# Will this change to a Trainium2 kernel pass its check?

The kernel runs 3 model parts in a row (switch, bloom560, glmedge) on the 8 cores of one Trainium2 chip. It is written with Tile and Bass and kept as a source tree under src/, which a build step joins into one file. The check builds it, runs it in the instruction-level simulator with the race detector on, and compares the outputs with a reference. The source before the change passes.

## The change

~~~diff
--- a/src/bloom560/front.py
+++ b/src/bloom560/front.py
@@ -1,6 +1,6 @@
 from src.bloom560.config import EPS, KIN
 from src.common.arena import BF
-from src.common.kernel import ACTF, ALU, CORES
+from src.common.kernel import ACTF, ALU
 def norm(k, first, rest):
     nc, a, v, s, dve, act = k.nc, k.a, k.nc.vector, k.nc.scalar, k.dve, k.act
     first[0].wait(v, first[1])
@@ -20,10 +20,4 @@
         k.pe.wait(eng, k.pe(last))
         out = a.z2t[:, :, 3 * i : 3 * i + 3, :].rearrange("p c k j -> p k c j")
         counter(copy(out, zt.rearrange("p (k c j) -> p k c j", k=3, c=2)))
-def gather(k):
-    a = k.a
-    with k.tc.collective(replica_groups=CORES, shared_outs=[a.zall2_0[:], a.zall2_1[:]], sems=2) as cc:
-        incs = [cc.remote_dma_broadcast_einops(out[:], a.z2t[:, c, :, :], remote_sem=cc.sems[c], repeat="R p k t -> S p R k t") for c, out in enumerate((a.zall2_0, a.zall2_1))]
-        for c, out in enumerate((a.zall2_0, a.zall2_1)):
-            cc.wait_inc(cc.sems[c], incs[c], acquire=[out[:]])
 
--- a/src/bloom560/prepare.py
+++ b/src/bloom560/prepare.py
@@ -8,13 +8,12 @@
         tick = k.pool(g.memset(tile[:], 0.0))
     return tick
 def pad(k):
-    a, g = k.a, k.nc.gpsimd
-    for tile in (a.qa2, a.ka2, a.qb2, a.kb2):
-        tick = k.pool(g.memset(tile[:], 0.0))
-    k.pool.wait(g, tick)
-    k.pool.wait(g, k.pool(g.memset(a.ka2[64:66, :], 1.0)))
-    g.memset(a.kb2[0:2, :], 1.0)
-    return k.pool(g.memset(a.v2[:, :, :, 64:65], 1.0))
+    a, v = k.a, k.nc.vector
+    for tile, rows in ((a.qa2, slice(64, 128)), (a.qb2, slice(0, 64)), (a.ka2, slice(64, 128)), (a.kb2, slice(0, 64))):
+        tick = k.dve(v.memset(tile[rows, :], 0.0))
+    k.dve.wait(v, tick)
+    v.memset(a.ka2[64:66, :], 1.0)
+    k.dve(v.memset(a.kb2[0:2, :], 1.0))
 def alongside(k):
     a, g, v, s, pool, dve, act = k.a, k.nc.gpsimd, k.nc.vector, k.nc.scalar, k.pool, k.dve, k.act
     ints = a.alibi2[:, 1, :].bitcast(a.counti.dtype)
@@ -36,10 +35,14 @@
     cast = dve(v.tensor_copy(a.bm2f[:], a.bm2[:]))
     dve.wait(s, cast)
     dve.wait(v, cast)
-    for t in range(KIN):
-        act.wait(v, act(s.activation(a.wqkv2[:, t, :, :], a.wraw2[:, :, t, :], ACTF.Copy, scale=a.ga2f[:, t : t + 1])))
-        out = a.wqkv2[0:43, t, :, :]
-        dve(v.scalar_tensor_tensor(out, a.wext2[0:43, :, t, :], a.gx2f[0:43, t : t + 1], out, op0=ALU.mult, op1=ALU.add))
+    scaled = None
+    for t in range(KIN + 1):
+        if scaled is not None:
+            act.wait(v, scaled)
+            out = a.wqkv2[0:43, t - 1, :, :]
+            dve(v.scalar_tensor_tensor(out, a.wext2[0:43, :, t - 1, :], a.gx2f[0:43, t - 1 : t], out, op0=ALU.mult, op1=ALU.add))
+        if t < KIN:
+            scaled = act(s.activation(a.wqkv2[:, t, :, :], a.wraw2[:, :, t, :], ACTF.Copy, scale=a.ga2f[:, t : t + 1]))
         yield
 def biases(k):
     nc, a, v, pe, dve = k.nc, k.a, k.nc.vector, k.pe, k.dve
--- a/src/bloom560/sections.py
+++ b/src/bloom560/sections.py
@@ -10,9 +10,10 @@
         k, "bloom_norm",
         pe="ps comb back_in ident z2 vrows wraw2 ba2 wext2 bx2",
         act="ps y0b mv2 z2t",
-        dve="ps y0b st2 mv2 z2 z2t cols bias2",
+        dve="ps y0b st2 mv2 z2 z2t cols bias2 qa2 qb2 ka2 kb2",
     ):
         prepare.biases(k)
+        prepare.pad(k)
         front.norm(k, *combine.combine(k))
 def attend(k):
     with section(
@@ -20,15 +21,14 @@
         pe="ps ident wqkv2 zall2_0 zall2_1 vt2 qa2 qb2 ka2 kb2 cc2 future pt2 v2 nat2",
         act="ps bias2 qa2 ka2 vt2 v2 slr2 pt2",
         dve="ps bias2 qb2 kb2 qa2 alibi2 negm2 slr2 cc2 rec2 nat2 mix2",
-        pool="qa2 ka2 qb2 kb2 v2 strip3 odd3",
+        pool="v2 strip3 odd3",
     ):
-        padded = prepare.pad(k)
+        ones = k.pool(k.nc.gpsimd.memset(k.a.v2[:, :, :, 64:65], 1.0))
         glm_front.constants(k)
         load.load_up(k, (7,))
         load.load_row_biases(k)
         load.load_down(k, range(2, 7))
-        for engine in (k.nc.scalar, k.nc.vector, k.nc.tensor):
-            k.pool.wait(engine, padded)
+        k.pool.wait(k.nc.scalar, ones)
         attention.attention(k, lambda c, free: qkv.project(k, c, free))
 def feed(k):
     nc = k.nc
--- a/src/common/exchange.py
+++ b/src/common/exchange.py
@@ -1,18 +1,39 @@
+from concourse import mybir
+from concourse.replica_groups import get_cc_xor_peer_info
 from src.common.arena import BF
 from src.common.kernel import CORES
-def exchange(k, out, in_, **pattern):
-    with k.tc.collective(replica_groups=CORES, shared_outs=[out], sems=1) as cc:
-        inc = cc.remote_dma_broadcast_einops(out, in_, remote_sem=cc.sems[0], **pattern)
-        cc.wait_inc(cc.sems[0], inc, acquire=[out])
-def to_outputs(k, i, tile):
-    nc, n = k.nc, tile.shape[1]
-    every, own, out = nc.dram_tensor(f"y{i}_all", [8, 128, n], BF), nc.dram_tensor(f"y{i}_own", [128, n], BF), k.outs[i]
-    nc.sync.dma_start(out=own[:, :], in_=tile[:])
-    exchange(k, every[:, :, :], own[:, :], repeat="R p f -> S R p f", strict_dest=False)
-    if i < 2:
-        nc.sync.dma_start(out=out[:, :].rearrange("(b r j) f -> r b j f", b=4, r=8), in_=every[:, :, :].rearrange("r (b j) f -> r b j f", b=4))
-        return
-    for n in range(4):
-        cols = out[:, 512 * n : 512 * n + 512].rearrange("p (s f) -> p s f", f=64)
-        nc.sync.dma_start(out=cols, in_=every[:, :, 64 * n : 64 * n + 64].rearrange("s p f -> p s f"))
+def exchange(k, parts, **pattern):
+    with k.tc.collective(replica_groups=CORES, shared_outs=[out for out, _ in parts], sems=len(parts)) as cc:
+        incs = [cc.remote_dma_broadcast_einops(out, in_, remote_sem=sem, **pattern) for (out, in_), sem in zip(parts, cc.sems)]
+        for (out, _), sem, inc in zip(parts, cc.sems, incs):
+            cc.wait_inc(sem, inc, acquire=[out])
+def to_rank0(k, tile, store):
+    tc, nc, n = k.tc, k.nc, tile.shape[1]
+    every = nc.dram_tensor(f"{tile.display_name}_all", [8, 128, n], BF)
+    with tc.collective(replica_groups=CORES, shared_outs=[every[:, :, :]], sems=1, stream="outputs") as cc:
+        for arm in tc.SwitchCoreId([mybir.EngineType.Pool, mybir.EngineType.SP], n=128):
+            rank = arm.logical % 8
+            if rank:
+                peer = get_cc_xor_peer_info(arm.logical, rank, node_id_4=arm.node_id_4)
+                route = dict(pid=peer.peer_pid, routing_id=peer.peer_routing_id, dma_engine_mask=peer.peer_dma_mask)
+                cc.remote_dma(every[rank, :, :], tile[:], remote_sem=cc.sems[0], **route)
+                continue
+            cc.wait_entry_barrier(synchronizes=[])
+            masks = [get_cc_xor_peer_info(arm.logical ^ r, r, node_id_4=arm.node_id_4).peer_dma_mask for r in range(1, 8)]
+            cc.wait_inc(cc.sems[0], sum(mask.bit_count() for mask in masks), acquire=[every[:, :, :]])
+            store(0, tile[:])
+            for r in range(1, 8):
+                store(r, every[r, :, :])
+def store_rows(k, out):
+    rows = out[:, :].rearrange("(b r j) f -> r b j f", b=4, r=8)
+    def store(rank, source):
+        if rank:
+            k.nc.sync.dma_start(out=rows[rank, :, :, :], in_=source.rearrange("(b j) f -> b j f", b=4))
+            return
+        for b in range(4):
+            k.nc.sync.dma_start(out=rows[0, b, :, :], in_=source[32 * b : 32 * b + 32, :])
+    return store
+def store_columns(k, out):
+    cols = out[:, :].rearrange("p (n s f) -> s p n f", n=4, s=8)
+    return lambda rank, source: k.nc.sync.dma_start(out=cols[rank, :, :, :], in_=source.rearrange("p (n f) -> p n f", n=4))
 
--- a/src/common/kernel.py
+++ b/src/common/kernel.py
@@ -11,8 +11,11 @@
         self.pe, self.act = Counter(tc, "pe", nc.tensor), Counter(tc, "act", nc.scalar)
         self.dve, self.pool = Counter(tc, "dve", nc.vector), Counter(tc, "pool", nc.gpsimd)
         self.stream = Stream(tc)
-        self.pid, self.pid_g, self.pid_s = nc.vector.partition_id(), nc.gpsimd.partition_id(), nc.sync.partition_id()
-        self.half, self.half_g, self.half_s = self.pid % 2, self.pid_g % 2, self.pid_s % 2
+        self.pid = nc.vector.partition_id()
+        self.half = self.pid % 2
+    def find_index(self):
+        self.pid_s = self.nc.sync.partition_id()
+        self.half_s = self.pid_s % 2
 def src(ap, offset, *dims):
     return bass.AP(ap, offset, [list(d) for d in dims])
 def chain(nc, out, pairs):
--- a/src/glmedge/mlp.py
+++ b/src/glmedge/mlp.py
@@ -1,4 +1,4 @@
-from src.common.kernel import ACTF, ALU, CORES
+from src.common.kernel import ACTF, ALU
 from src.glmedge.config import FT, KT
 BANKS = (0, 1, 2, 7)
 def fold(k, loaded):
@@ -46,13 +46,6 @@
         pe.wait(eng, pe(last))
         out = (a.part3_1 if n // 2 else a.part3_0)[:, :, 64 * (n % 2) : 64 * (n % 2) + 64]
         c(copy(out, a.bank(BANKS[n]).rearrange("p (s f) -> p s f", s=8)))
-def scatter(k):
-    a = k.a
-    outs, ins = (a.parts3_0, a.parts3_1), (a.part3_0, a.part3_1)
-    with k.tc.collective(replica_groups=CORES, shared_outs=[out[:] for out in outs], sems=2) as cc:
-        incs = [cc.remote_dma_broadcast_einops(out[:], part[:], remote_sem=cc.sems[i], rearrange="R p S f -> S p R f") for i, (out, part) in enumerate(zip(outs, ins))]
-        for i, out in enumerate(outs):
-            cc.wait_inc(cc.sems[i], incs[i], acquire=[out[:]])
 def add_up(k):
     nc, a, pe = k.nc, k.a, k.pe
     for i, (parts, eng, c, copy) in enumerate(((a.parts3_0, nc.scalar, k.act, nc.scalar.copy), (a.parts3_1, nc.vector, k.dve, nc.vector.tensor_copy))):
--- a/src/schedule.py
+++ b/src/schedule.py
@@ -1,28 +1,27 @@
-from src.bloom560 import front as bloom_front
 from src.bloom560 import sections as bloom
-from src.common.exchange import exchange, to_outputs
-from src.glmedge import mlp as glm_mlp
+from src.common.exchange import exchange, store_columns, store_rows, to_rank0
 from src.glmedge import sections as glm
 from src.switch import sections as switch
-ROWS = "R (S j) a f -> S (R j) a f"
+HEADS, ROWS = "R p S t -> S p R t", "R (S j) a f -> S (R j) a f"
 def run(k):
     a = k.a
-    switch.attend(k)
-    exchange(k, a.got1[:], a.mix1[:], rearrange="R p S t -> S p R t")
-    switch.dispatch(k)
-    exchange(k, a.sent_in[:], a.sent[:], rearrange=ROWS, sizes=dict(j=16))
-    switch.expert(k)
-    exchange(k, a.back_in[:], a.back[:], rearrange=ROWS, sizes=dict(j=16))
-    bloom.begin(k)
-    bloom_front.gather(k)
-    bloom.attend(k)
-    exchange(k, a.got2[:], a.mix2[:], rearrange="R p S t -> S p R t")
-    to_outputs(k, 0, a.y0b)
-    bloom.feed(k)
-    exchange(k, a.x4[:], a.x4own[:], repeat="R p k m -> S p R k m")
-    glm.feed(k)
-    glm_mlp.scatter(k)
-    to_outputs(k, 1, a.y1b)
-    glm.finish(k)
-    to_outputs(k, 2, a.y2b)
+    with k.tc.manual_schedule():
+        switch.attend(k)
+        exchange(k, [(a.got1[:], a.mix1[:])], rearrange=HEADS)
+        switch.dispatch(k)
+        exchange(k, [(a.sent_in[:], a.sent[:])], rearrange=ROWS, sizes=dict(j=16))
+        switch.expert(k)
+        exchange(k, [(a.back_in[:], a.back[:])], rearrange=ROWS, sizes=dict(j=16))
+        bloom.begin(k)
+        exchange(k, [(out[:], a.z2t[:, c, :, :]) for c, out in enumerate((a.zall2_0, a.zall2_1))], repeat="R p k t -> S p R k t")
+        to_rank0(k, a.y0b, store_rows(k, k.outs[0]))
+        bloom.attend(k)
+        exchange(k, [(a.got2[:], a.mix2[:])], rearrange=HEADS)
+        bloom.feed(k)
+        exchange(k, [(a.x4[:], a.x4own[:])], repeat="R p k m -> S p R k m")
+        to_rank0(k, a.y1b, store_rows(k, k.outs[1]))
+        glm.feed(k)
+        exchange(k, [(a.parts3_0[:], a.part3_0[:]), (a.parts3_1[:], a.part3_1[:])], rearrange="R p S f -> S p R f")
+        glm.finish(k)
+        to_rank0(k, a.y2b, store_columns(k, k.outs[2]))
 
--- a/src/switch/experts.py
+++ b/src/switch/experts.py
@@ -31,8 +31,8 @@
         if m >= 2:
             dve.wait(s, ticks[m - 2])
         k.act.wait(v, k.act(s.activation(a.relu1[:, m % 2, :], out[:, 0:SLOTS], ACTF.Relu)))
+        ticks.append(dve(v.tensor_tensor(a.hid1[:, m, 0:SLOTS], a.relu1[:, m % 2, :], out[:, 256 : 256 + SLOTS], op=ALU.mult)))
         next(aside, None)
-        ticks.append(dve(v.tensor_tensor(a.hid1[:, m, 0:SLOTS], a.relu1[:, m % 2, :], out[:, 256 : 256 + SLOTS], op=ALU.mult)))
     return ticks
 def down(k, hid, zeros):
     nc, a, pe = k.nc, k.a, k.pe
--- a/src/switch/front.py
+++ b/src/switch/front.py
@@ -2,7 +2,7 @@
 from src.common.kernel import ACTF, ALU
 from src.common.norm import mean_square
 from src.switch.config import D, EPS, KT
-ON_ACT = (1, 2, 4, 5, 7)
+ON_ACT = (1, 3, 4, 5, 7)
 def load_x(k, half):
     x = k.ins["switch_x"][512 * half : 512 * half + 512, :].rearrange("(p i) f -> p i f", i=4)
     ticket = k.stream.load(k.a.x1all, k.a.x1all[:, 4 * half : 4 * half + 4, :], x)
@@ -18,7 +18,8 @@
     tick = pe(last)
     eng, c, copy = (nc.scalar, k.act, nc.scalar.copy) if i in ON_ACT else (nc.vector, k.dve, nc.vector.tensor_copy)
     pe.wait(eng, tick)
-    ready[i] = c, c(copy(a.h1t[:, :, 128 * i : 128 * i + 128], turned.rearrange("p (k t) -> p k t", k=KT)))
+    at = 512 * (i // 4) + i % 4
+    ready[i] = c, c(copy(a.h1t[:, :, at : 512 * (i // 4) + 512 : 4], turned.rearrange("p (k t) -> p k t", k=KT)))
 def square(k, got, i, last):
     nc, a = k.nc, k.a
     eng, c, junk = (nc.scalar, k.act, a.junk_s) if i % 2 else (nc.vector, k.dve, a.junk_v)
@@ -39,7 +40,8 @@
     for i in range(4):
         for term in (a.r1h, a.r1l):
             row = term[:, 4 * half + i : 4 * half + i + 1].broadcast_to([128, 128])
-            last = nc.tensor.matmul(a.bank(half)[:, i::4], row, a.ident[:], start=term is a.r1h, stop=term is a.r1l)
+            last = nc.tensor.matmul(a.bank(half)[:, 128 * i : 128 * i + 128], row, a.ident[:], start=term is a.r1h, stop=term is a.r1l)
     k.pe.wait(s, k.pe(last))
-    return act(s.copy(a.rb1[:, 512 * half : 512 * half + 512], a.bank(half))), r1
+    out = a.rb1[:, 512 * half : 512 * half + 512].rearrange("p (t i) -> p i t", i=4)
+    return act(s.copy(out, a.bank(half).rearrange("p (i t) -> p i t", i=4))), r1
 
--- a/src/switch/qkv.py
+++ b/src/switch/qkv.py
@@ -24,9 +24,8 @@
     dve.wait(nc.tensor, folded[0])
     k.act.wait(nc.tensor, folded[1])
     ready[4 + n][0].wait(nc.tensor, ready[4 + n][1])
-    natural = lambda bank: bank.rearrange("p (t i) -> p i t", i=4)
-    key = pe(chain(nc, natural(a.bank(2 + n)), ((a.w_qkv[:, t, 1, :], a.h1t[:, t, cols]) for t in range(KT))))
-    query = pe(chain(nc, natural(a.bank(4 + n)), ((a.w_qkv[:, t, 0, :], a.h1t[:, t, cols]) for t in range(KT))))
+    key = pe(chain(nc, a.bank(2 + n), ((a.w_qkv[:, t, 1, :], a.h1t[:, t, cols]) for t in range(KT))))
+    query = pe(chain(nc, a.bank(4 + n), ((a.w_qkv[:, t, 0, :], a.h1t[:, t, cols]) for t in range(KT))))
     k.act.wait(v, rb)
     pe.wait(v, key)
     kt = dve(v.tensor_tensor(a.k1[:, cols], a.bank(2 + n), a.rb1[:, cols], op=ALU.mult))
@@ -46,7 +45,7 @@
     free[0].wait(nc.tensor, free[1])
     out = a.bank(6 + n)
     for i in range(4):
-        tok = slice(512 * n + 128 * i, 512 * n + 128 * i + 128)
+        tok = slice(512 * n + i, 512 * n + 512, 4)
         last = chain(nc, out[:, 128 * i : 128 * i + 128], ((a.h1t[:, t, tok], a.w_qkv[:, t, 2, :]) for t in range(KT)))
     pe.wait(s, pe(last))
     k.pool.wait(s, ones)
--- a/src/switch/route.py
+++ b/src/switch/route.py
@@ -35,9 +35,9 @@
     k.dve.wait(nc.tensor, read)
     k.pe.wait(v, k.pe(nc.tensor.matmul(a.bank(6)[:, 17:18], a.blocks[:], a.nrowb[:, 0:1], start=True, stop=True)))
     return k.dve(v.tensor_copy(a.nrow[:, 1:2], a.bank(6)[:, 17:18]))
-def sender(k):
+def sender(k, read):
     a, g = k.a, k.nc.gpsimd
-    k.dve.wait(g, k.dve.n)
+    k.dve.wait(g, read)
     k.pool.wait(g, k.pool(g.tensor_copy(a.gownf[:], a.gown[:])))
     for c in range(8):
         cols, rank = slice(16 * c, 16 * c + 16), a.rank[:, c : c + 1]
--- a/src/switch/sections.py
+++ b/src/switch/sections.py
@@ -24,6 +24,7 @@
         got_w = qkv.load_w(k, (1, 0))
         got_x |= front.load_x(k, 1)
         got_w |= qkv.load_w(k, (2,))
+        k.find_index()
         got_g, got_b = route.load_gates(k), load.load_bias(k)
         got_m = columns.direct(k, a.gm1, "switch_g_m", 6)
         load.load_out_projection(k)
@@ -59,10 +60,10 @@
         v1 = qkv.project_v(k, 1, folded_v, r1, ones, ready[7])
         read = route.read_counts(k, route.count(k, masked, v0))
         started = route.starts(k, read)
+        route.sender(k, read)
+        route.receiver(k, started)
         ready = [(k.dve, read), (k.act, v1), (k.pool, late)]
         attention.attention(k, {"ready": ready, "zeros": zeros, "bias": got_b})
-        route.sender(k)
-        route.receiver(k, started)
 def dispatch(k):
     a = k.a
     with section(
~~~

## Review

The change moves the padding of the bloom query and key tiles, the route sender and receiver and the output gather. Which sections, engines and waits do the switch sections declare around attend and dispatch, where route.sender and route.receiver now run earlier?

~~~text
$ cat -n src/switch/sections.py | sed -n '1,80p'
1	from src.bloom560 import load as bloom_load
2	from src.bloom560 import prepare
3	from src.common import columns, constants
4	from src.common.norm import LN_EXP
5	from src.common.order import section
6	from src.switch import attention, experts, front, load, outproj, qkv, route
7	def attend(k):
8	    nc, a = k.nc, k.a
9	    with section(
10	        k, "switch_attention",
11	        pe="ps ident x1all h1t r1h r1l w_qkv mown mexp mall ones below blocks nrowb qa1 qb1 k1 p1 pt1 v1 nat1 flip",
12	        act="ps x1all junk_s r1 rb1 h1t w_qkv w_raw ga1f v1 s1 negm1 p1 pt1",
13	        dve="ps ga1 gm1 ga1f gm1f x1all junk_v r1 rb1 h1t w_qkv w_raw k1 qa1 qb1 gown gall mown mall mine mexp rank nrow nrowb cnt row16 "
14	        "counti bias_a bias_b s1 negm1 pt1 rec1 nat1 mix1",
15	        pool=constants.ALL + " r1 r1h r1l v1 mix1 qa1 qb1 rank sel pos16 selg gown gownf row16 nrow val compact count",
16	    ):
17	        nc.scalar.preload_act_table_set(LN_EXP)
18	        early, late = constants.build(k)
19	        ones = k.pool(nc.gpsimd.memset(a.v1[:, :, :, 64:65], 1.0))
20	        for tile in (a.qa1, a.qb1, a.mix1):
21	            zeros = k.pool(nc.gpsimd.memset(tile[:], 0.0))
22	        got_x = front.load_x(k, 0)
23	        got_c = columns.direct(k, a.ga1, "switch_g_a", 6)
24	        got_w = qkv.load_w(k, (1, 0))
25	        got_x |= front.load_x(k, 1)
26	        got_w |= qkv.load_w(k, (2,))
27	        got_g, got_b = route.load_gates(k), load.load_bias(k)
28	        got_m = columns.direct(k, a.gm1, "switch_g_m", 6)
29	        load.load_out_projection(k)
30	        load.load_own_tokens(k)
31	        load.load_expert(k)
32	        bloom_load.load_vectors(k)
33	        columns.load_turned(k)
34	        bloom_load.load_out_projection(k)
35	        bloom_load.load_up(k, range(2))
36	        k.pool.wait(nc.tensor, early)
37	        ready, last = {}, {}
38	        for i in range(4):
39	            front.turn(k, got_x, ready, i)
40	            front.square(k, got_x, i, last)
41	        rb0, r0 = front.rstd(k, 0, last)
42	        nc.vector.wait_ge(*got_c)
43	        gain = k.dve(nc.vector.tensor_copy(a.ga1f[:], a.ga1[:]))
44	        folded = qkv.fold_gain(k, got_w, gain, (0, 1))
45	        for i in range(4, 8):
46	            front.turn(k, got_x, ready, i)
47	            front.square(k, got_x, i, last)
48	        k.pool.wait(nc.vector, zeros)
49	        qkv.project_qk(k, 0, ready, folded, rb0)
50	        rb1, r1 = front.rstd(k, 1, last)
51	        folded_v = qkv.fold_gain(k, got_w, gain, (2,))
52	        qkv.project_qk(k, 1, ready, folded, rb1)
53	        qkv.query_b(k)
54	        constants.build_rows(k, late)
55	        masked = route.masks(k, got_g)
56	        nc.vector.wait_ge(*got_m)
57	        k.dve(nc.vector.tensor_copy(a.gm1f[:], a.gm1[:]))
58	        v0 = qkv.project_v(k, 0, folded_v, r0, ones, ready[6])
59	        v1 = qkv.project_v(k, 1, folded_v, r1, ones, ready[7])
60	        read = route.read_counts(k, route.count(k, masked, v0))
61	        started = route.starts(k, read)
62	        ready = [(k.dve, read), (k.act, v1), (k.pool, late)]
63	        attention.attention(k, {"ready": ready, "zeros": zeros, "bias": got_b})
64	        route.sender(k)
65	        route.receiver(k, started)
66	def dispatch(k):
67	    a = k.a
68	    with section(
69	        k, "switch_dispatch",
70	        pe="ps ident selg compact xo got1 wo1 sel h1 rhl",
71	        act="ps junk_s rr sent",
72	        dve="ps comb expand ncmax cnt flag h1 rr rhl sent",
73	        pool="gx2 bx2 wext2",
74	    ):
75	        bloom_load.load_qkv(k, prepare.zero(k))
76	        route.turn(k)
77	        route.overflow(k)
78	        outproj.select(k, outproj.project(k))
79	def expert(k):
80	    nc, a = k.nc, k.a
~~~

Lines 63 to 65 show sender and receiver after attention.attention in the source before the change; the diff moves them ahead of it. Section switch_attention lists rank, row16, nrow and mall under several engines. In route.py, which ticks does each function wait on, and what does sender(k, read) lose against the old wait on the whole of dve?

~~~text
$ cat -n src/switch/route.py | sed -n '1,80p'
1	import concourse.bass as bass
2	from src.common.arena import BF
3	from src.common.kernel import ALU, AX, src
4	from src.switch.config import SLOTS, WINDOW
5	def load_gates(k):
6	    g, st, a = k.ins["switch_gates"], k.stream, k.a
7	    tickets = [st.load(a.gall, a.gall[32 * b : 32 * b + 32, :, :], src(g, 2048 * b, (8, 32), (256, 8), (1, 8))) for b in range(4)]
8	    return tickets, st.load(a.gown, a.gown[:], src(g, k.pid_s * 256, (2048, 4), (8, 32), (1, 8)))
9	def masks(k, got):
10	    a, v, dve = k.a, k.nc.vector, k.dve
11	    for ticket in (*got[0], got[1]):
12	        v.wait_ge(*ticket)
13	    v.tensor_scalar(a.mown[:], a.gown[:], 0.0, None, op0=ALU.not_equal)
14	    dve.wait(v, dve(v.tensor_scalar(a.mall[:], a.gall[:], 0.0, None, op0=ALU.not_equal)))
15	    dve.wait(v, dve(v.tensor_copy(a.mine[:], a.mall[:, :, bass.ds(k.pid, 1)].rearrange("p r c -> p (r c)"))))
16	    return dve(v.tensor_copy(a.mexp[:], a.mine[:].unsqueeze(2).broadcast_to([128, 8, 16])))
17	def count(k, masked, free):
18	    nc, a, ps = k.nc, k.a, k.a.bank(6)
19	    k.dve.wait(nc.tensor, masked)
20	    k.act.wait(nc.tensor, free)
21	    nc.tensor.matmul(ps[:, 0:8], a.below[:], a.mown[:], start=True, stop=True)
22	    nc.tensor.matmul(ps[:, 16:17], a.mexp[:].rearrange("p d j -> p (d j)"), a.ones[:, 0:1], start=True, stop=True)
23	    return k.pe(nc.tensor.matmul(ps[0:1, 64:128], a.ones[:, 0:1], a.mall[:].rearrange("p r c -> p (r c)"), start=True, stop=True))
24	def read_counts(k, counted):
25	    a, v, dve, ps = k.a, k.nc.vector, k.dve, k.a.bank(6)
26	    k.pe.wait(v, counted)
27	    rank = dve(v.scalar_tensor_tensor(a.rank[:], ps[:, 0:8], 1.0, a.mown[:], op0=ALU.add, op1=ALU.mult))
28	    v.tensor_copy(a.nrow[:, 0:1], ps[:, 16:17])
29	    v.tensor_copy(a.nrowb[:, 0:1], ps[:, 16:17])
30	    dve.wait(v, rank)
31	    v.tensor_scalar(a.rank[:], a.rank[:], -1.0, None, op0=ALU.add)
32	    return dve(v.tensor_copy(a.cnt[0:1, :], ps[0:1, 64:128]))
33	def starts(k, read):
34	    nc, a, v = k.nc, k.a, k.nc.vector
35	    k.dve.wait(nc.tensor, read)
36	    k.pe.wait(v, k.pe(nc.tensor.matmul(a.bank(6)[:, 17:18], a.blocks[:], a.nrowb[:, 0:1], start=True, stop=True)))
37	    return k.dve(v.tensor_copy(a.nrow[:, 1:2], a.bank(6)[:, 17:18]))
38	def sender(k):
39	    a, g = k.a, k.nc.gpsimd
40	    k.dve.wait(g, k.dve.n)
41	    k.pool.wait(g, k.pool(g.tensor_copy(a.gownf[:], a.gown[:])))
42	    for c in range(8):
43	        cols, rank = slice(16 * c, 16 * c + 16), a.rank[:, c : c + 1]
44	        g.tensor_scalar(a.sel[:, :, cols], a.pos16[:], rank, None, op0=ALU.is_equal)
45	        last = g.tensor_scalar(a.selg[:, :, cols], a.pos16[:], rank, a.gownf[:, c : c + 1], op0=ALU.is_equal, op1=ALU.mult)
46	    k.pool(last)
47	def receiver(k, started):
48	    a, g, pool = k.a, k.nc.gpsimd, k.pool
49	    k.dve.wait(g, started)
50	    g.tensor_scalar(a.val[:, 0, :], a.row16[:], a.nrow[:, 0:1], None, op0=ALU.is_lt)
51	    pool.wait(g, pool(g.tensor_scalar(a.val[:, 1, :], a.row16[:], a.nrow[:, 1:2], 1.0, op0=ALU.add, op1=ALU.add)))
52	    pool.wait(g, pool(g.tensor_tensor(a.val[:, 0, :], a.val[:, 0, :], a.val[:, 1, :], op=ALU.mult)))
53	    pool.wait(g, pool(g.tensor_scalar(a.val[:, 0, :], a.val[:, 0, :], -1.0, None, op0=ALU.add)))
54	    g.tensor_scalar(a.compact[:, 0, :], a.count[:], a.val[:, 0, 0:1], None, op0=ALU.is_equal)
55	    pool(g.tensor_scalar(a.compact[:, 1, :], a.count[:], a.val[:, 0, 1:2], None, op0=ALU.is_equal))
56	def turn(k):
57	    nc, a, v = k.nc, k.a, k.nc.vector
58	    bank = a.bank(7, dtype=BF)
59	    for h in range(2):
60	        nc.tensor.transpose(bank[:, 128 * h : 128 * h + 128], a.selg[:, h, :], a.ident[:])
61	        for s in range(2):
62	            last = nc.tensor.transpose(bank[:, 256 + 256 * s + 128 * h : 384 + 256 * s + 128 * h], a.compact[:, h, 128 * s : 128 * s + 128], a.ident[:])
63	    k.pe.wait(v, k.pe(last))
64	    v.tensor_copy(a.comb[:].rearrange("p h t -> p (h t)"), bank[:, 0:256])
65	    k.dve(v.tensor_copy(a.expand[:].rearrange("p s h t -> p (s h t)"), bank[:, 256:768]))
66	def overflow(k):
67	    a, v, dve = k.a, k.nc.vector, k.dve
68	    one = lambda i: a.ncmax[0:1, i : i + 1]
69	    v.tensor_reduce(one(9), a.cnt[0:1, :], axis=AX.X, op=ALU.max)
70	    dve.wait(v, dve(v.tensor_reduce(a.ncmax[0:1, 0:8], a.cnt[0:1, :].rearrange("p (r c) -> p c r", c=8), axis=AX.X, op=ALU.add)))
71	    dve.wait(v, dve(v.tensor_reduce(one(8), a.ncmax[0:1, 0:8], axis=AX.X, op=ALU.max)))
72	    dve.wait(v, dve(v.tensor_scalar(one(8), one(8), float(SLOTS), None, op0=ALU.is_gt)))
73	    dve.wait(v, dve(v.tensor_scalar(one(9), one(9), float(WINDOW), None, op0=ALU.is_gt)))
74	    dve.wait(v, dve(v.tensor_tensor(one(10), one(8), one(9), op=ALU.max)))
75	    dve(v.tensor_copy(a.flag[0:1, 0:1], one(10)))
~~~

route.py lines 38 to 55 showed that sender writes gownf, sel and selg and receiver writes val and compact on gpsimd; the old wait was on k.dve.n, the new one on the tick of line 32. That could free overwrites of bytes that attention still reads. Where does the source under src/common place these tiles?

~~~text
$ grep -rnE '\b(sel|selg|gownf|val|compact|rank|row16|pos16|count|qa2|ka2|qb2|kb2|v2|part3_0|parts3_0|z2t|y0b|y1b|y2b)\b.*[=:(]|def (place|tile|alloc|section|free)' src/common
src/common/stream.py:20:    for sem, count in tickets:
src/common/order.py:17:def section(k, name, **uses):
src/common/constants.py:33:    pool.wait(g, pool(g.tensor_copy(a.count[:], a.counti[:])))
src/common/constants.py:35:    pool.wait(g, pool(g.tensor_copy(a.pos16[:].rearrange("p a j -> p (a j)"), a.counti[:, 0:32])))
src/common/constants.py:42:    dve.wait(v, dve(v.tensor_copy(a.row16[:, 0:1], a.counti[:, 0:1])))
src/common/constants.py:43:    return dve(v.tensor_scalar(a.row16[:, 1:2], a.row16[:, 0:1], 16.0, None, op0=ALU.add))
~~~

Which files does the source tree hold?

~~~text
$ wc -l src/*
    1 src/NAME
  110 src/bloom560/attention.py
    4 src/bloom560/config.py
   28 src/bloom560/front.py
   36 src/bloom560/load.py
   35 src/bloom560/mlp.py
   47 src/bloom560/outproj.py
   23 src/bloom560/plan.py
   59 src/bloom560/prepare.py
   30 src/bloom560/qkv.py
   54 src/bloom560/sections.py
  206 src/build.py
   35 src/common/arena.py
   16 src/common/columns.py
   43 src/common/constants.py
   17 src/common/exchange.py
   22 src/common/kernel.py
   16 src/common/norm.py
   30 src/common/order.py
   21 src/common/stream.py
    3 src/glmedge/config.py
   41 src/glmedge/front.py
   13 src/glmedge/load.py
   63 src/glmedge/mlp.py
   14 src/glmedge/plan.py
   14 src/glmedge/sections.py
   29 src/main.py
   27 src/schedule.py
  103 src/switch/attention.py
   12 src/switch/combine.py
    6 src/switch/config.py
   69 src/switch/experts.py
   44 src/switch/front.py
   23 src/switch/load.py
   47 src/switch/outproj.py
   38 src/switch/plan.py
   56 src/switch/qkv.py
   75 src/switch/route.py
   98 src/switch/sections.py
 1608 total
~~~

The grep placed none of the tiles, but constants.py lines 33 to 43 showed count, pos16 and row16 being written on the counters pool and dve, and plan.py files exist. Which addresses does src/switch/plan.py give to sel, selg, gownf, val and compact, and to tiles of attention?

~~~text
$ cat -n src/switch/plan.py | sed -n '1,38p'
1	from src.common.arena import A0, BF, F32, I32, WD2, WU2, stack
2	from src.switch.config import SLOTS
3	E0 = WD2
4	N0 = WU2 + 37_376
5	PLAN = {
6	    **stack(E0, ("w_e_gate", [6, 1536], BF), ("w_e_up", [6, 1536], BF), ("w_e_down", [12, 768], BF), end=WU2),
7	    **stack(N0, ("w_raw", [3, 6, 192], BF), ("w_qkv", [6, 3, 128], BF), ("wo1", [8, 768], BF), end=WU2 + 65_536),
8	    **stack(WU2 + 28_672, ("xo", [768], BF)),
9	    **stack(WU2 + 30_720, ("bias_a", [1920], BF), ("bias_b", [1408], BF), end=N0),
10	    **stack(A0, ("x1all", [8, 768], BF), ("h1t", [6, 1024], BF)),
11	    **stack(WU2 + 24_576, ("rb1", [1024], F32)),
12	    **stack(A0, ("s1", [2, 1024], F32), ("p1", [2, 1024], BF), ("pt1", [2, 1024], BF), ("nat1", [4, 64], BF)),
13	    **stack(A0 + 24_576, ("qa1", [1024], BF), ("k1", [1024], BF), ("v1", [8, 2, 65], BF), ("qb1", [512], BF), ("mix1", [8, 128], BF), ("got1", [8, 128], BF)),
14	    **stack(
15	        A0 + 35_872,
16	        ("sel", [2, 128], BF), ("comb", [2, 128], BF), ("compact", [2, 256], BF), ("expand", [2, 2, 128], BF),
17	        ("sent_in", [2, 768], BF), ("back_in", [2, 768], BF),
18	    ),
19	    **stack(WU2 + 21_504, ("junk_v", [768], BF), ("junk_s", [768], BF)),
20	    **stack(
21	        A0,
22	        ("h1", [768], BF), ("sent", [2, 768], BF), ("hc", [6, SLOTS], BF), ("hid1", [12, 192], BF), ("eo", [2, 768], BF),
23	        ("back", [2, 768], BF), ("relu1", [2, SLOTS], F32), end=A0 + 22_016,
24	    ),
25	    **stack(
26	        A0 + 48_160,
27	        ("r1", [8], F32), ("r1h", [8], BF), ("r1l", [8], BF), ("negm1", [12], F32), ("rec1", [4], F32), ("rr", [8], F32), ("rhl", [2], BF), end=A0 + 48_640,
28	    ),
29	}
30	ROUTE = stack(
31	    WU2 + 61_184,
32	    ("count", [256], F32),
33	    ("pos16", [2, 16], F32),
34	    ("row16", [2], F32),
35	    ("counti", [256], I32),
36	    ("gown", [8], BF), ("gownf", [8], F32), ("gall", [8, 8], BF), ("mown", [8], BF), ("mall", [8, 8], BF), ("mine", [8], BF), ("mexp", [8, 16], BF),
37	    ("rank", [8], F32), ("val", [2, 2], F32), ("nrow", [2], F32), ("nrowb", [2], BF), ("cnt", [64], F32), ("selg", [2, 128], BF), ("ncmax", [12], F32), ("flag", [2], I32), end=WU2 + 65_536,
38	)
~~~

What part do the pe, act, dve and pool lists play in the section helper of src/common/order.py when qa2, qb2, ka2 and kb2 move to bloom_norm?

~~~text
$ cat -n src/common/order.py | sed -n '1,30p'
1	from contextlib import contextmanager
2	class Counter:
3	    def __init__(self, tc, name, engine):
4	        self.sem, self.engine, self.n = tc.alloc_semaphore(name), engine, 0
5	        self.seen = {}
6	    def __call__(self, ins, by=1):
7	        ins.then_inc(self.sem, by)
8	        self.n += by
9	        return self.n
10	    def wait(self, engine, tick):
11	        if tick > self.seen.get(engine, 0):
12	            engine.wait_ge(self.sem, tick)
13	            self.seen[engine] = tick
14	    def reset(self):
15	        self.n, self.seen = 0, {}
16	@contextmanager
17	def section(k, name, **uses):
18	    counters = dict(pe=k.pe, act=k.act, dve=k.dve, pool=k.pool)
19	    for c in counters.values():
20	        c.reset()
21	    k.stream.reset()
22	    done = {}
23	    with k.tc.tile_critical(name=name, done=done):
24	        yield
25	        for which, names in uses.items():
26	            c = counters[which]
27	            assert c.n, (name, which)
28	            done.setdefault((c.sem, c.n), []).extend(getattr(k.a, x)[:] for x in names.split())
29	        for key, tensors in k.stream.done.items():
30	            done.setdefault(key, []).extend(tensors)
~~~

Which addresses and shapes does src/bloom560/plan.py give to qa2, qb2, ka2, kb2, v2, z2t and y0b, and which tiles share those bytes?

~~~text
$ cat -n src/bloom560/plan.py | sed -n '1,23p'
1	from src.common.arena import A0, BF, F32, W0, WD2, WO2, WQ2, WU2, stack
2	PLAN = {
3	    **{f"wd2_{c}": (WD2 + 8192 * c, [4, 1024], BF) for c in range(8)},
4	    **{f"wu2_{c}": (WU2 + 8192 * c, [4096], BF) for c in range(8)},
5	    **stack(WO2, ("wo2", [8, 1024], BF)),
6	    **stack(WQ2, ("wraw2", [3, 6, 128], BF), ("wqkv2", [6, 3, 128], BF), end=A0),
7	    **stack(A0 + 24_576, ("wext2", [3, 6, 128], BF)),
8	    **stack(W0 + 57_344, ("alibi2", [2, 1024], F32), end=WU2),
9	    **stack(
10	        A0,
11	        ("y0b", [768], BF), ("z2", [768], BF), ("z2t", [2, 6, 64], BF), ("qa2", [1024], BF), ("ka2", [1024], BF), ("qb2", [1024], BF), ("kb2", [1024], BF),
12	        ("vt2", [1024], BF), ("v2", [8, 2, 65], BF), ("pt2", [4, 512], BF), ("nat2", [4, 64], BF), end=A0 + 22_016,
13	    ),
14	    **stack(A0 + 22_016, ("zall2_0", [8, 6, 64], BF), ("zall2_1", [8, 6, 64], BF), ("mix2", [8, 128], BF), ("got2", [8, 128], BF)),
15	    **stack(A0 + 22_016, ("hid2", [32, 128], BF), ("h3t", [8, 128], BF), ("z3", [1024], BF)),
16	    **stack(A0 + 38_944, ("y1b", [1024], BF), ("brow2", [2, 1024], BF), end=A0 + 45_088),
17	    **stack(
18	        A0 + 47_136,
19	        ("slope2", [2], BF), ("ga2", [6], BF), ("ba2", [6], BF), ("gx2", [6], BF), ("bx2", [6], BF), ("ga2f", [6], F32), ("gx2f", [6], F32),
20	        ("gm2", [8], BF), ("bm2", [8], BF), ("gm2f", [8], F32), ("bm2f", [8], F32), ("slr2", [2, 8], F32), ("negm2", [2, 8], F32),
21	        ("cc2", [2, 8, 2], BF), ("rec2", [8], F32), ("bias2", [4], F32), ("st2", [4, 6], F32), ("mv2", [2], F32), ("shift2", [1], F32), end=A0 + 48_160,
22	    ),
23	}
~~~

The plans put sel at A0 + 35872, compact behind it and selg in ROUTE, apart from s1, p1, pt1, nat1 and mix1; qa2 to kb2 share bytes with hc, hid1 and eo. The open hazards are those overwrites, index users before find_index, an undrained fold generator, and the output count and queues. Where are the indices and the generator used?

~~~text
$ grep -rnE 'pid_g|half_g|pid_s|half_s|aside|alongside|next\(|yield|SwitchCoreId|k\.pool\.n|pool\.n\b|dve\.n\b|act\.n\b|stream = |eo\[|hid1\[' src
src/bloom560/attention.py:30:        dve.wait(v, dve.n)
src/bloom560/attention.py:107:    ready(project(1, [(k.dve, k.dve.n)]))
src/bloom560/prepare.py:18:def alongside(k):
src/bloom560/prepare.py:23:    yield
src/bloom560/prepare.py:28:    yield
src/bloom560/prepare.py:43:        yield
src/switch/experts.py:19:def gate_up(k, ready, aside):
src/switch/experts.py:34:        next(aside, None)
src/switch/experts.py:35:        ticks.append(dve(v.tensor_tensor(a.hid1[:, m, 0:SLOTS], a.relu1[:, m % 2, :], out[:, 256 : 256 + SLOTS], op=ALU.mult)))
src/switch/experts.py:45:            last = nc.tensor.matmul(first, a.hid1[:, m, 0:128], a.w_e_down[:, m, lo:hi], start=m == 0, stop=m == FT - 1)
src/switch/experts.py:47:        done.append((k.act, k.act(nc.scalar.copy(a.eo[:, 0, lo:hi], first))))
src/switch/experts.py:50:            last = nc.tensor.matmul(part, a.hid1[:, m, 128:192], a.w_e_down[:, m, lo:hi], start=m < 2, stop=m >= FT - 2)
src/switch/experts.py:52:        done.append((k.dve, k.dve(nc.vector.tensor_copy(a.eo[:, 1, lo:hi], second))))
src/switch/experts.py:62:            last = chain(nc, out, ((a.expand[:, s, h, :], a.eo[:, s, lo:hi]) for s in range(2)))
src/switch/sections.py:88:        tail = k.pool(nc.gpsimd.memset(a.hid1[:, :, experts.SLOTS :], 0.0))
src/switch/sections.py:92:        aside = prepare.alongside(k)
src/switch/sections.py:93:        hid = experts.gate_up(k, ready, aside)
src/switch/sections.py:96:        for _ in aside:
src/switch/route.py:8:    return tickets, st.load(a.gown, a.gown[:], src(g, k.pid_s * 256, (2048, 4), (8, 32), (1, 8)))
src/switch/route.py:40:    k.dve.wait(g, k.dve.n)
src/switch/load.py:7:        st.load(a.bias_a, a.bias_a[:], src(pb, k.half_s * (2 * 2047), (1, 128), (1, 1920))),
src/switch/load.py:8:        st.load(a.bias_b, a.bias_b[:], src(pb, 2047 + 512 - k.half_s * 512, (1, 128), (1, 1408))),
src/switch/load.py:16:    k.stream.load(k.a.xo, k.a.xo[:], src(k.ins["switch_x"], k.pid_s * (32 * D), (256 * D, 4), (D, 32), (1, D)))
src/switch/load.py:20:        w = k.ins[f"switch_w_{name}"][bass.ds(k.pid_s, 1), :, :].rearrange(order, p=128)
src/common/order.py:24:        yield
src/common/kernel.py:13:        self.stream = Stream(tc)
src/common/kernel.py:14:        self.pid, self.pid_g, self.pid_s = nc.vector.partition_id(), nc.gpsimd.partition_id(), nc.sync.partition_id()
src/common/kernel.py:15:        self.half, self.half_g, self.half_s = self.pid % 2, self.pid_g % 2, self.pid_s % 2
src/glmedge/front.py:24:    dve.wait(v, dve.n)
~~~

Which files and lines of the library define manual_schedule, collective with its stream argument, remote_dma, wait_entry_barrier and SwitchCoreId?

~~~text
$ grep -rnE 'def (manual_schedule|collective|remote_dma|remote_dma_broadcast_einops|wait_entry_barrier|wait_inc|SwitchCoreId|tile_critical|_?exit\w*|get_cc_xor_peer_info|_entry\w*|_?handshake\w*)\b|stream: |manual_schedule' lib/concourse
(library or docs, not printed)
~~~

The first grep closed the index users: pid_g and half_g stand in kernel.py, pid_s and half_s in route.py and load.py after find_index; sections.py line 96 drains the generator. The second pointed to tile_rust.pyi and integration.py. What do the pages say of manual_schedule and of increments on output streams?

~~~text
$ grep -rnE 'manual_schedule|SwitchCoreId|stream=|cc\.remote_dma\(|peer_dma_mask|wait_entry_barrier|bit_count' docs
(library or docs, not printed)
~~~

The pages, at 02-tile.md line 184, state that in a manual region the engines named in engines=, or all engines if that argument is absent, keep the written order, while Tile goes on adding the waits for data. Counts on the output stream stay open. Which lines under src/bloom560 write or read qa2, ka2, qb2, kb2 and v2?

~~~text
$ grep -rnE 'qa2|ka2|qb2|kb2|a\.v2|z2\b|z2t|y0b' src/bloom560
src/bloom560/sections.py:11:        pe="ps comb back_in ident z2 vrows wraw2 ba2 wext2 bx2",
src/bloom560/sections.py:12:        act="ps y0b mv2 z2t",
src/bloom560/sections.py:13:        dve="ps y0b st2 mv2 z2 z2t cols bias2",
src/bloom560/sections.py:20:        pe="ps ident wqkv2 zall2_0 zall2_1 vt2 qa2 qb2 ka2 kb2 cc2 future pt2 v2 nat2",
src/bloom560/sections.py:21:        act="ps bias2 qa2 ka2 vt2 v2 slr2 pt2",
src/bloom560/sections.py:22:        dve="ps bias2 qb2 kb2 qa2 alibi2 negm2 slr2 cc2 rec2 nat2 mix2",
src/bloom560/sections.py:23:        pool="qa2 ka2 qb2 kb2 v2 strip3 odd3",
src/bloom560/sections.py:37:        pe="ps ones brow2 ident y0b got2 wo2 z3 h3t hid2 y1b odd3h " + " ".join(f"wu2_{i} wd2_{i}" for i in range(8)),
src/bloom560/front.py:7:    one = dve(v.bn_stats(out=a.st2[:, 0, :], in_=a.y0b[:, 0:256]))
src/bloom560/front.py:9:    v.bn_stats(out=a.st2[:, 1, :], in_=a.y0b[:, 256:768])
src/bloom560/front.py:15:    dve.wait(nc.tensor, dve(v.tensor_scalar(a.z2[:], a.y0b[:], a.mv2[:, 0:1], a.mv2[:, 1:2], op0=ALU.subtract, op1=ALU.mult)))
src/bloom560/front.py:19:            last = nc.tensor.transpose(zt[:, 128 * t : 128 * t + 128], a.z2[:, 3 * i + t :: KIN], a.ident[:])
src/bloom560/front.py:21:        out = a.z2t[:, :, 3 * i : 3 * i + 3, :].rearrange("p c k j -> p k c j")
src/bloom560/front.py:26:        incs = [cc.remote_dma_broadcast_einops(out[:], a.z2t[:, c, :, :], remote_sem=cc.sems[c], repeat="R p k t -> S p R k t") for c, out in enumerate((a.zall2_0, a.zall2_1))]
src/bloom560/plan.py:11:        ("y0b", [768], BF), ("z2", [768], BF), ("z2t", [2, 6, 64], BF), ("qa2", [1024], BF), ("ka2", [1024], BF), ("qb2", [1024], BF), ("kb2", [1024], BF),
src/bloom560/outproj.py:12:        nc.tensor.matmul(a.ps[:, lo:hi], a.ident[:], a.y0b[:, at : at + hi - lo], start=False, stop=False, skip_group_check=True)
src/bloom560/attention.py:10:        self.q, self.key = (k.a.qb2, k.a.kb2) if self.h else (k.a.qa2, k.a.ka2)
src/bloom560/attention.py:67:            last = nc.tensor.matmul(out, p, a.v2[:, j, self.h, :], start=j == 0 and i == first, stop=i == j, skip_group_check=True)
src/bloom560/prepare.py:12:    for tile in (a.qa2, a.ka2, a.qb2, a.kb2):
src/bloom560/prepare.py:15:    k.pool.wait(g, k.pool(g.memset(a.ka2[64:66, :], 1.0)))
src/bloom560/prepare.py:16:    g.memset(a.kb2[0:2, :], 1.0)
src/bloom560/prepare.py:17:    return k.pool(g.memset(a.v2[:, :, :, 64:65], 1.0))
src/bloom560/qkv.py:20:        tile_a, tile_b, bias, scale = (a.ka2, a.kb2, a.bias2[:, 1:2], 1.0) if m else (a.qa2, a.qb2, a.bias2[:, 0:1], 0.125)
src/bloom560/qkv.py:29:    t["v"] = k.act, k.act(s.copy(a.v2[:, 4 * c : 4 * c + 4, :, 0:64], vt.rearrange("p (i h e) -> p i h e", i=4, h=2)))
~~~

integration.py line 7088 was named as the start of collective: what does its text say of the increments that a body sends and waits for?

~~~text
$ cat -n lib/concourse/kernels/custom_comms/integration.py | sed -n '7088,7167p'
(library or docs, not printed)
~~~

The grep showed v2 column 64 read at attention.py line 67 and columns 0 to 63 written by scalar at qkv.py line 29; the collective text read was for another entry point and did not settle the counts of the output stream. Does the changed kernel pass, with that point weighed as open?

## Verdict

1. Sender and receiver move ahead of attention. Before, sender waited on k.dve.n; now on read (route.py line 32), issued after rank; receiver waits on started. plan.py puts sel at A0 + 35872, while s1, p1, pt1, nat1 end at A0 + 16896; selg and val lie in ROUTE. No overlap with these was found.
2. Padding moves to vector in bloom_norm. The tiles qa2 to kb2 share bytes with hc, hid1 and eo of the earlier section. 02-tile.md line 184 says Tile keeps adding data waits. The dve list of bloom_norm now names the four tiles. Half-tile zeroing relies on project writing the other half; the row slices in qkv.py were not read, so this is open, likely sound.
3. v2 ones: scalar waits for the pool tick, and scalar writes the rest (qkv.py line 29). The tensor wait on scalar is likely.
4. find_index: the users of pid_s and half_s (route.py line 8, load.py lines 7 to 20) are called after it, judging by function names.
5. Folding generator: nine yields if KIN is 6, and sections.py line 96 drains it.
6. Token order: the strided h1t columns and the strided tok slice match. The waits in qkv.py were not read; open.
7. The heaviest risk is to_rank0: increments against bit_count, release of the source, SP blocking. Its library code was not read. It remains open and likely comes out well.

Forecast: passes.

## The check

~~~text
tile_stack_switch_bloom560_glmedge.py: 37 modules, 1455 lines
Relative error of output 0 in the simulator: 4.050e-03
Relative error of output 1 in the simulator: 6.750e-03
Relative error of output 2 in the simulator: 8.001e-03
1 passed
~~~

## What the pass rests on

The check passed on all three outputs. The sender now runs ahead of attention and its order with vector rests on one tick, read, at route.py. Does a tick one lower, which leaves out the subtraction at line 31 of read_counts, still order the reads of rank?

In read_counts the tick rank follows the first write of a.rank; the subtraction of 1 at line 31 carries no tick of its own, and the next tick, returned as read, follows it. The wait of sender on read guards the gpsimd reads of a.rank for sel and selg. With read - 1, gpsimd waits for the first write alone, so the in-place subtraction on vector and the reads on gpsimd are unordered. The race detector should report a data race on rank.

~~~diff
--- a/src/switch/route.py
+++ b/src/switch/route.py
@@ -37,7 +37,7 @@
     return k.dve(v.tensor_copy(a.nrow[:, 1:2], a.bank(6)[:, 17:18]))
 def sender(k, read):
     a, g = k.a, k.nc.gpsimd
-    k.dve.wait(g, read)
+    k.dve.wait(g, read - 1)
     k.pool.wait(g, k.pool(g.tensor_copy(a.gownf[:], a.gown[:])))
     for c in range(8):
         cols, rank = slice(16 * c, 16 * c + 16), a.rank[:, c : c + 1]
~~~

The build should succeed, and the simulator should stop with a RaceCondition on the tensor rank between the vector subtraction at route.py line 31 and a gpsimd tensor_scalar in sender at line 44 or 45.

~~~text
tile_stack_switch_bloom560_glmedge.py: 37 modules, 1455 lines
E   concourse.bass_interp.WorkerRaceCondition: Worker process crashed during simulation: 1 (exit code 1), 2 (exit code 1), 3 (exit code 1), 4 (exit code 1), 5 (exit code 1), 6 (exit code 1), 7 (exit code 1), 8 (exit code 1)
E   Worker 1 raised bass_rust.RaceCondition: Single-core race (core 0)
E   READ(timed_kernel/rank_161) without proper synchronization with prior op WRITE(timed_kernel/rank_161) which is DVE instruction #41, but this READ is only synchronized with DVE instructions through #38.
E   Prior Instruction I-665 : DVE TensorScalarPtr wait:S[dve]>=23 out=[dt.float32@timed_kernel/rank_161_set:[[8, 128], [1, 8]]] in=[dt.float32@timed_kernel/rank_161_set:[[8, 128], [1, 8]], -1] op0=AluOpType.add reverse0=False op1=AluOpType.bypass reverse1=False apply_transpose=False is_tensor_scalar_addr=False is_scalar_tensor_tensor=False is_tensor_tensor_scan=False negate_second_output=False  layer=timed_kernel
E   Current Instruction I-674 :  PL TensorScalarPtr wait:S[pool]>=16 out=[dt.bfloat16@timed_kernel/sel_128_set:[[256, 128], [128, 2], [1, 16]]] in=[dt.float32@timed_kernel/pos16_151_set:[[32, 128], [1, 32]], dt.float32@timed_kernel/rank_161_set:[[8, 128], [1, 1]]] op0=AluOpType.is_equal reverse0=False op1=AluOpType.bypass reverse1=False apply_transpose=False is_tensor_scalar_addr=False is_scalar_tensor_tensor=False is_tensor_tensor_scan=False negate_second_output=False  layer=timed_kernel
E   Prior WRITE AP: PhysicalAccessPattern(ap=[[8, 128], [1, 8]], offset=0, dtype=dt.float32, dynamic_ap_info=None, memref='timed_kernel/rank_161', memsetref='timed_kernel/rank_161_set', shape_register=None, bass_ap=None)
E   Current READ AP: PhysicalAccessPattern(ap=[[8, 128], [1, 1]], offset=0, dtype=dt.float32, dynamic_ap_info=None, memref='timed_kernel/rank_161', memsetref='timed_kernel/rank_161_set', shape_register=None, bass_ap=None)
E   Shadow view of prior WRITE:354
E   Shadow view of current READ:359
E   Prior Instruction Traceback:
E     File "test_sim_stack_switch_bloom560_glmedge.py", line 1161, in test_tile_stack_switch_bloom560_glmedge
E       _rtest()
E     File "test_sim_stack_switch_bloom560_glmedge.py", line 867, in test_tile_stack_switch_bloom560_glmedge
E       _ret = tile_stack_switch_bloom560_glmedge_kernel(tc, ins, outs)
E     File "src/main.py:29, in tile_stack_switch_bloom560_glmedge_kernel
E       schedule__run(k)
E     File "src/schedule.py:9, in schedule__run
E       switch_sections__attend(k)
E     File "src/switch/sections.py:61, in switch_sections__attend
E       read = switch_route__read_counts(k, switch_route__count(k, masked, v0))
E     File "src/switch/route.py:31, in switch_route__read_counts
E       v.tensor_scalar(a.rank[:], a.rank[:], -1.0, None, op0=common_kernel__ALU.add)
E   Current Instruction Traceback:
E     File "test_sim_stack_switch_bloom560_glmedge.py", line 1161, in test_tile_stack_switch_bloom560_glmedge
E       _rtest()
E     File "test_sim_stack_switch_bloom560_glmedge.py", line 867, in test_tile_stack_switch_bloom560_glmedge
E       _ret = tile_stack_switch_bloom560_glmedge_kernel(tc, ins, outs)
E     File "src/main.py:29, in tile_stack_switch_bloom560_glmedge_kernel
E       schedule__run(k)
E     File "src/schedule.py:9, in schedule__run
E       switch_sections__attend(k)
E     File "src/switch/sections.py:63, in switch_sections__attend
E       switch_route__sender(k, read)
E     File "src/switch/route.py:44, in switch_route__sender
E       g.tensor_scalar(a.sel[:, :, cols], a.pos16[:], rank, None, op0=common_kernel__ALU.is_equal)
E   caused by RuntimeError: in instruction I-674: OpDebugInfo(OpDebugInfoData { op_name: None, tensorizer_id: None, filename: Some("tile_stack_switch_bloom560_glmedge.py"), lineno: Some(1189), bass_funcname: Some("switch_route__sender"), kernel_name: Some("test_tile_stack_switch_bloom560_glmedge:timed_kernel"), 
E   (The other workers' errors are in this exception's `raised`, and on stderr.)
1 failed
~~~

## Why

In src/switch/route.py, read_counts writes a.rank at line 27, subtracts 1 in place at line 31 without a tick of its own, and returns the dve tick of line 32 as read. The changed sender, now ahead of attention.attention, waits on gpsimd for read before it reads a.rank for sel and selg. The changed kernel passed; with read - 1 the run stopped in a RaceCondition on rank, between the vector write of line 31 and the gpsimd read of line 44. This isolates that one wait; the runs do not isolate the padding, the token order, the fold generator, manual_schedule or to_rank0. In these runs, the sender's wait held where its dve tick came after the last write of rank, and failed where the tick came before that write.

Read before the verdict: src/switch/sections.py:1-80, src/switch/route.py:1-80, src/switch/plan.py:1-38, src/common/order.py:1-30, src/bloom560/plan.py:1-23, lib/concourse/kernels/custom_comms/integration.py:7088-7167.
